# Will this change to a Trainium2 kernel pass its check?

The kernel runs 3 model parts in a row (pythia410, gru, glmedge) on the 8 cores of one Trainium2 chip. It is written with Tile and Bass and kept as a source tree under src/, which a build step joins into one file. The check builds it, runs it in the instruction-level simulator with the race detector on, and compares the outputs with a reference. The source before the change passes.

## The change

~~~diff
--- a/src/gru/config.py
+++ b/src/gru/config.py
@@ -1,6 +1,6 @@
 from src.common.names import ALL
 STEPS, B, KT = 8, 64, 8
-GROUPS = ((0, 1), (1, 3), (3, 5), (5, 7), (7, 8))
+GROUPS = ((0, 1), (1, 3), (3, 5), (5, 6), (6, 8))
 EPS = 1e-5
 N = "gru_"
 def spec():
--- a/src/pythia410/ln.py
+++ b/src/pythia410/ln.py
@@ -15,6 +15,7 @@
     _, r = rsqrt(dve, dve, m.rs[0:n, j:j + 1], m.mv[0:n, j, 1:2], EPS, [m.sc[0:n, i, j:j + 1] for i in range(3)])
     dve.wait(r)
     a = dve.mark(e.tensor_scalar(m.xh[0:n, j, :], x, m.mv[0:n, j, 0:1], m.rs[0:n, j:j + 1], op0=ALU.subtract, op1=ALU.mult))
+    yield 0.0
     bank = ring.take(pe)
     pe.wait(a, k.ready)
     tx = bank.bf16(BF16, KT, n)
--- a/src/schedule.py
+++ b/src/schedule.py
@@ -24,13 +24,16 @@
     loads.small(p, Q, w.pi)
     loads.up_weights(p, S, w.pi)
     loads.down_weights(p, S, w.pi)
-    run(norm(L, p, k, ring, w.X, 0))
+    A, B, C = norm(L, p, k, ring, w.X, 0), norm(L, p, k, ring, w.X, 1), qkv(L, p, k, ring, 0)
+    run(A)
     prepare.qkv(L, p, k, ring)
-    run(norm(L, p, k, ring, w.X, 1))
     prepare.angles(L, p, k, ring)
+    next(B)
+    next(C)
+    next(C)
+    prepare.constants(L, p, k)
     prepare.up(L, p, ring)
-    prepare.constants(L, p, k)
-    run(qkv(L, p, k, ring, 0), up(L, p, ring, 0))
+    run(B, C, up(L, p, ring, 0), attend.peaks(L, p, k, ring, 0), attend.peaks(L, p, k, ring, 1))
 def others(w):
     L, k, v, g, e = w.L, w.k, w.v, w.g, w.e
     e_prepare.tables(L, e)
@@ -45,15 +48,19 @@
     L, p, ring = w.L, w.p, w.ring
     yield from qkv(L, p, w.k, ring, c)
     yield from up(L, p, ring, c)
+    for t in (2 * c, 2 * c + 1):
+        yield from attend.peaks(L, p, w.k, ring, t)
 def back(w, c):
     L, p, ring = w.L, w.p, w.ring
-    for f in (attend.peaks, attend.shift, attend.weights, attend.mix):
+    for f in (attend.shift, attend.weights, attend.mix):
         for t in (2 * c, 2 * c + 1):
             yield from f(L, p, w.k, ring, t)
     yield from attend.turn_mix(L, p, w.k, ring, c)
     yield from down(L, p, ring, w.X, c)
-def whole(c):
-    return 5.8 + 0.36 * (4 * c + 3)
+def fronts(c):
+    return 7.8 + 0.13 * (4 * c + 3)
+def backs(c):
+    return 5.5 + 0.23 * (4 * c + 3)
 def close(w):
     for c in range(5):
         yield from total(w.L, w.p, w.k, w.ring, w.X, c, w.y0d)
@@ -69,9 +76,12 @@
         yield from g_mlp.widen(L, g, ring, w.X, s0, s1)
         yield from g_mlp.narrow(L, g, w.v, w.k, ring, w.X, w.y1d, w.e.yg[:], s0, s1)
 def glm_keys(w):
+    for q in range(2):
+        e_loads.keys(w.e, w.S, w.ei, q)
     for q in range(6):
-        e_loads.keys(w.e, w.S, w.ei, q)
         yield from e_prepare.keys(w.L, w.e, w.k, w.ring, q)
+        if q < 4:
+            e_loads.keys(w.e, w.S, w.ei, q + 2)
 def glm(w):
     L, e, k, ring = w.L, w.e, w.k, w.ring
     yield from e_project.rms(L, e, w.v, k, ring, w.pid, w.g.yg_in)
@@ -86,22 +96,20 @@
     begin(w)
     g_loads.recurrent(g, S, w.gi, w.pid)
     loads.columns(p, S, w.pi, w.pid)
-    C, G, R, K, E = close(w), gru_steps(w), gru_rows(w), glm_keys(w), glm(w)
-    F = 7.5
-    phase([(back(w, 0), whole(0)), (front(w, 1), F)], [(others(w), (6, 8, 9, 10))])
+    C, G, R, K, E, M = close(w), gru_steps(w), gru_rows(w), glm_keys(w), glm(w), g_prepare.mlp(w.L, g, w.v, w.ring)
+    def both(c):
+        return [(back(w, c), backs(c)), (front(w, c + 1), fronts(c + 1))]
+    phase(both(0), [(others(w), (5, 8, 9, 10))])
     g_loads.mlp(g, S, w.gi)
-    phase([(back(w, 1), whole(1)), (front(w, 2), F)],
-          [(C, (6, 7)), (G, (12, 12.2, 12.4, 13, 13)), (g_prepare.mlp(w.L, g, w.v, w.ring), (15,))])
+    phase(both(1), [(C, (5, 7)), (K, (8,)), (G, (11, 11.2, 11.4, 12, 12.5)), (M, (14,))])
     e_loads.values(e, S, w.ei)
-    phase([(back(w, 2), whole(2)), (front(w, 3), F)],
-          [(G, (0, 0.2, 0.4, 1, 1)), (C, (6, 7)), (R, (3, 9, 12, 14)), (K, (4, 16)), (G, (12, 12.2, 12.4, 13, 13)), (R, (18, 19))])
+    phase(both(2), [(G, (0, 0.2, 0.4, 1, 1.5)), (K, (3,)), (R, (4, 9, 11, 15)), (C, (5, 7)), (G, (11, 11.2, 11.4, 12, 12.5)), (K, (16,))])
     e_loads.kv_weights(e, S, w.ei)
     e_loads.q_weights(e, S, w.ei, p.xT_done[3])
-    phase([(back(w, 3), whole(3)), (front(w, 4), F)],
-          [(G, (0, 0.2, 0.4, 1, 1)), (C, (6, 7)), (R, (3, 9, 12, 14)), (K, (4, 9, 14, 18)), (G, (12, 12.2, 12.4, 13, 13)), (R, (18, 19))])
+    phase(both(3), [(G, (0, 0.2, 0.4, 1, 1.5)), (R, (0, 2)), (K, (2, 4, 6)), (R, (4, 9, 11, 15)), (C, (5, 7)), (G, (11, 11.2, 11.4, 12, 12.5))])
     e_loads.out_weights(e, S, w.ei, p.xT_done[4])
-    phase([(back(w, 4), whole(4))],
-          [(G, (0, 0.2, 0.4, 1, 1)), (C, (6, 7)), (R, (3, 6, 8, 10, 12, 12)), (G, (9, 9, 9, 9.5, 9.5)), (E, (6, 7, 7, 7, 7, 7, 7, 7, 9, 10, 11, 11, 12))])
-    phase([], [(C, (0.5,)), (G, (0, 0, 0, 1, 1)), (R, (2, 3, 4, 5, 6, 7)), (E, (2, 3, 4, 5, 6, 7)), (C, (5, 6))])
+    phase([(back(w, 4), backs(4))],
+          [(R, (0, 1)), (G, (0, 0.2, 0.4, 1, 1.5)), (C, (5, 6)), (E, (2, 3, 3, 3, 3, 3, 3, 3, 5, 5.5, 6, 7, 8)), (R, (4, 7, 8, 10)), (G, (8, 8.2, 8.4, 9, 9.5))])
+    phase([], [(R, (0, 1)), (E, (0, 1, 1)), (G, (2, 2, 2, 2, 2)), (C, (2.5,)), (R, (3, 4, 5, 6, 7, 8)), (E, (3, 3.5, 4, 5, 6, 7)), (C, (3.5, 6))])
     run(C, G, K, R, E)
 
~~~

## Review

The diff moves norm, qkv, peaks and key loads into new orders in src/schedule.py. What orders do the lines before the change set between norm, prepare, qkv, up and peaks?

~~~text
$ cat -n src/schedule.py | sed -n '1,80p'
1	from src.common.weave import phase, run
2	from src.glmedge import attend as e_attend
3	from src.glmedge import loads as e_loads
4	from src.glmedge import prepare as e_prepare
5	from src.glmedge import project as e_project
6	from src.glmedge.output import output
7	from src.gru import loads as g_loads
8	from src.gru import mlp as g_mlp
9	from src.gru import prepare as g_prepare
10	from src.gru import steps
11	from src.gru.config import GROUPS
12	from src.pythia410 import attend, loads, prepare
13	from src.pythia410.down import down
14	from src.pythia410.ln import norm
15	from src.pythia410.qkv import qkv
16	from src.pythia410.total import total
17	from src.pythia410.up import up
18	def begin(w):
19	    L, S, Q, k, p, ring = w.L, w.S, w.Q, w.k, w.p, w.ring
20	    loads.tokens(p, S, w.pi, w.pid, 0)
21	    loads.qkv_weights(p, S, w.pi)
22	    loads.tokens(p, S, w.pi, w.pid, 1)
23	    loads.vectors(p, Q, w.pi)
24	    loads.small(p, Q, w.pi)
25	    loads.up_weights(p, S, w.pi)
26	    loads.down_weights(p, S, w.pi)
27	    run(norm(L, p, k, ring, w.X, 0))
28	    prepare.qkv(L, p, k, ring)
29	    run(norm(L, p, k, ring, w.X, 1))
30	    prepare.angles(L, p, k, ring)
31	    prepare.up(L, p, ring)
32	    prepare.constants(L, p, k)
33	    run(qkv(L, p, k, ring, 0), up(L, p, ring, 0))
34	def others(w):
35	    L, k, v, g, e = w.L, w.k, w.v, w.g, w.e
36	    e_prepare.tables(L, e)
37	    g_loads.vectors(v, w.S, w.gi)
38	    e_loads.vectors(v, w.S, w.ei)
39	    e_loads.angles(e, w.S, w.ei)
40	    yield 0.0
41	    v.turn(L, w.ring.take(L.pe), k.ident, k.ready)
42	    yield from g_prepare.state(L, g, k, w.ring)
43	    yield from e_prepare.rotation(L, e, k)
44	def front(w, c):
45	    L, p, ring = w.L, w.p, w.ring
46	    yield from qkv(L, p, w.k, ring, c)
47	    yield from up(L, p, ring, c)
48	def back(w, c):
49	    L, p, ring = w.L, w.p, w.ring
50	    for f in (attend.peaks, attend.shift, attend.weights, attend.mix):
51	        for t in (2 * c, 2 * c + 1):
52	            yield from f(L, p, w.k, ring, t)
53	    yield from attend.turn_mix(L, p, w.k, ring, c)
54	    yield from down(L, p, ring, w.X, c)
55	def whole(c):
56	    return 5.8 + 0.36 * (4 * c + 3)
57	def close(w):
58	    for c in range(5):
59	        yield from total(w.L, w.p, w.k, w.ring, w.X, c, w.y0d)
60	def gru_steps(w):
61	    for s in range(8):
62	        yield from steps.drive(w.L, w.g, w.k, w.p.xg, w.p.xg_in, s)
63	        yield from steps.step(w.L, w.g, w.X, s)
64	def gru_rows(w):
65	    L, g, ring = w.L, w.g, w.ring
66	    for s0, s1 in GROUPS:
67	        yield from g_mlp.project(L, g, w.v, ring, w.X, w.p.odd, s0, s1)
68	        yield from g_mlp.norm(L, g, w.k, ring, s0, s1)
69	        yield from g_mlp.widen(L, g, ring, w.X, s0, s1)
70	        yield from g_mlp.narrow(L, g, w.v, w.k, ring, w.X, w.y1d, w.e.yg[:], s0, s1)
71	def glm_keys(w):
72	    for q in range(6):
73	        e_loads.keys(w.e, w.S, w.ei, q)
74	        yield from e_prepare.keys(w.L, w.e, w.k, w.ring, q)
75	def glm(w):
76	    L, e, k, ring = w.L, w.e, w.k, w.ring
77	    yield from e_project.rms(L, e, w.v, k, ring, w.pid, w.g.yg_in)
78	    yield from e_project.project(L, e, ring)
79	    yield from e_project.rotate(L, e, k, ring)
80	    yield from e_attend.scores(L, e, k, ring)
~~~

The old begin runs norm 0, prepare.qkv, norm 1, angles, up and constants before qkv 0, and old back ran attend.peaks for chunk c first. The change moves peaks into front(c+1), ahead of or beside back(c). Which tiles, with which semaphores and rotating slots, do peaks, shift, weights and mix in src/pythia410/attend.py use?

~~~text
$ cat -n src/pythia410/attend.py | sed -n '1,80p'
1	from src.common.names import ACT, ALU, AX, BF16, P
2	from src.common.pe import turn
3	from src.pythia410.config import SCALE
4	def peaks(L, m, k, ring, t):
5	    pe, dve, j, ts = L.pe, L.dve, t % 2, slice(t * P, (t + 1) * P)
6	    nk = (t + 1) * P
7	    n_c = -(-nk // 512)
8	    for h in range(2):
9	        for c in range(n_c):
10	            n = min(512, nk - c * 512)
11	            bank = ring.take(pe)
12	            s = bank.f32(n)
13	            pe.wait(m.qk_in[t])
14	            ins = pe.eng.matmul(s, m.qk[0:64, h, ts], m.qk[0:64, 2 + h, c * 512:c * 512 + n], start=True, stop=(c < n_c - 1))
15	            if c == n_c - 1:
16	                ins = pe.eng.matmul(s[:, n - P:n], k.ident[:], k.mask[:, 0, :], start=False, stop=True)
17	            a = pe.mark(ins)
18	            dve.wait(a, m.nm_free[j])
19	            if n_c == 1:
20	                b = dve.mark(dve.eng.tensor_reduce(m.nm[:, j, h:h + 1], s, axis=AX.X, op=ALU.max, negate=True))
21	            else:
22	                b = dve.mark(dve.eng.tensor_reduce(m.mx[:, j, h, c:c + 1], s, axis=AX.X, op=ALU.max))
23	            bank.free = (b,)
24	            yield 0.03 + n * 0.0005
25	        if n_c > 1:
26	            dve.wait(b)
27	            b = dve.mark(dve.eng.tensor_reduce(m.nm[:, j, h:h + 1], m.mx[:, j, h, 0:n_c], axis=AX.X, op=ALU.max, negate=True))
28	    m.nm_in[t] = b
29	def shift(L, m, k, ring, t):
30	    pe, act, j, ts = L.pe, L.act, t % 2, slice(t * P, (t + 1) * P)
31	    bank = ring.take(pe)
32	    pe.wait(m.nm_in[t])
33	    out = bank.bf16(BF16, P)[64:66, :]
34	    m.nm_free[j] = a = pe.mark(turn(pe, out, m.nm[:, j, :], k.ident))
35	    act.wait(a)
36	    m.nm_in[t] = act.mark(act.eng.copy(m.qk[64:66, 0:2, ts], out.unsqueeze(1).to_broadcast([2, 2, P])))
37	    bank.free = (m.nm_in[t],)
38	    yield 0.07
39	def weights(L, m, k, ring, t):
40	    pe, act, ts = L.pe, L.act, slice(t * P, (t + 1) * P)
41	    for h in range(2):
42	        slot = 2 * (t % 2) + h
43	        for j0 in range(0, t + 1, 4):
44	            jn = min(4, t + 1 - j0)
45	            bank = ring.take(pe)
46	            s = bank.f32(jn, P)
47	            pe.wait(m.nm_in[t], m.ones_in)
48	            for j in range(j0, j0 + jn):
49	                ins = pe.eng.matmul(s[:, j - j0, :], m.qk[0:66, 2 + h, j * P:(j + 1) * P], m.qk[0:66, h, ts], start=True, stop=(j != t))
50	                if j == t:
51	                    ins = pe.eng.matmul(s[:, j - j0, :], k.ident[:], k.mask[:, 1, :], start=False, stop=True)
52	            a = pe.mark(ins)
53	            act.wait(a, m.pT_free[slot])
54	            m.pT_in[slot] = act.mark(act.eng.activation(m.pT[:, slot, j0:j0 + jn, :], s, ACT.Exp, scale=SCALE))
55	            bank.free = (m.pT_in[slot],)
56	            yield 0.06 * jn
57	def mix(L, m, k, ring, t):
58	    pe, dve, r = L.pe, L.dve, t % 2
59	    bank = ring.take(pe)
60	    o = bank.f32(2, 65)
61	    for h in range(2):
62	        slot = 2 * r + h
63	        pe.wait(m.pT_in[slot], m.v_in[t], m.ones_in)
64	        for j in range(t + 1):
65	            ins = pe.eng.matmul(o[:, h, :], m.pT[:, slot, j, :], m.va[:, j, h, :], start=(j == 0), stop=(j == t))
66	        m.pT_free[slot] = a = pe.mark(ins)
67	        if h == 0:
68	            yield 0.055 * (t + 1)
69	    dve.wait(a)
70	    b = dve.mark(dve.eng.reciprocal(m.rc[:, r, :], o[:, :, 64]))
71	    dve.wait(b, m.mix_free[r])
72	    b = dve.mark(dve.eng.tensor_tensor(m.mix[:, r], o[:, :, 0:64], m.rc[:, r, :].unsqueeze(2).to_broadcast([P, 2, 64]), op=ALU.mult))
73	    bank.free = (b,)
74	    m.mix_in[t] = b
75	    yield 0.055 * (t + 1)
76	def turn_mix(L, m, k, ring, c):
77	    pe, dve = L.pe, L.dve
78	    bank = ring.take(pe)
79	    out = bank.bf16(BF16, 2, P)
80	    for j in range(2):
~~~

attend.py answers it: nm has slots j = t % 2; peaks on DVE waits nm_free[j], set in shift at line 34, so slot reuse depends on shift(t-2) being emitted before peaks(t). The hunk in ln.py adds a yield between xh and its turn, and begin leaves B suspended. What state, tile or value does norm hold across that yield?

~~~text
$ cat -n src/pythia410/ln.py | sed -n '1,45p'
1	from src.common.names import ALU, BF16, P
2	from src.common.norms import rsqrt
3	from src.common.pe import turn
4	from src.pythia410.config import EPS, KT, D
5	def norm(L, m, k, ring, X, j):
6	    pe, act, dve = L.pe, L.act, L.dve
7	    e, n = dve.eng, (P, 32)[j]
8	    x = m.xin[0:n, j, :]
9	    dve.wait(*m.x_in[j])
10	    e.bn_stats(m.st[0:n, j, 0, :], x[:, 0:512])
11	    a = dve.mark(e.bn_stats(m.st[0:n, j, 1, :], x[:, 512:1024]))
12	    dve.wait(a)
13	    a = dve.mark(e.bn_aggr(m.mv[0:n, j, :], m.st[0:n, j].rearrange("p a s -> p (a s)")))
14	    dve.wait(a)
15	    _, r = rsqrt(dve, dve, m.rs[0:n, j:j + 1], m.mv[0:n, j, 1:2], EPS, [m.sc[0:n, i, j:j + 1] for i in range(3)])
16	    dve.wait(r)
17	    a = dve.mark(e.tensor_scalar(m.xh[0:n, j, :], x, m.mv[0:n, j, 0:1], m.rs[0:n, j:j + 1], op0=ALU.subtract, op1=ALU.mult))
18	    bank = ring.take(pe)
19	    pe.wait(a, k.ready)
20	    tx = bank.bf16(BF16, KT, n)
21	    for i in range(KT):
22	        ins = turn(pe, tx[:, i, :], m.xh[0:n, j, i:D:KT], k.ident)
23	    b = pe.mark(ins)
24	    act.wait(b)
25	    chunks = range(4) if j == 0 else (4,)
26	    src = tx.rearrange("p k (c t) -> p c t k", t=32)
27	    for i, c in enumerate(chunks):
28	        sent = act.mark(act.eng.copy(m.xs[:, c], src[:, i]))
29	        m.xT_in[c], _ = X.xhat.gather(m.xT[c][:], m.xs[:, c], "R p t k -> S p R t k", sent)
30	    bank.free = (sent,)
31	    yield 0.3
~~~

The emission order of back and front inside a phase decides the nm slot hazard named from attend.py lines 18 and 34. The diff uses run and phase, which line 1 of src/schedule.py imports from src.common.weave. How does phase order the generators, and how does run treat one that is partly advanced?

~~~text
$ cat -n src/common/weave.py | sed -n '1,60p'
1	def run(*stages):
2	    for s in stages:
3	        for _ in s:
4	            pass
5	def phase(mains, timed=()):
6	    clock, rows = 0.0, [[chain, whole, 0.0] for chain, whole in mains]
7	    due = sorted(((t, n, chain) for n, (chain, times) in enumerate(timed) for t in times), key=lambda x: x[:2])
8	    while rows or due:
9	        if due and (not rows or due[0][0] <= clock):
10	            clock += next(due.pop(0)[2], 0.0)
11	            continue
12	        row = min(rows, key=lambda r: r[2] / r[1])
13	        cost = next(row[0], None)
14	        if cost is None:
15	            rows.remove(row)
16	        else:
17	            row[2] += cost
18	            clock += cost
~~~

ln.py holds m.xh live across the yield, while m.xin is last read at line 17 before it; weave.py shows run is sequential and phase picks the lowest ratio of cost to whole. Hazards so far: nm slots, xh, xin, st and sc bytes against what prepare writes while B is suspended. Where are these names of norm, and nm and mx of peaks, placed in src/?

~~~text
$ grep -rnE '\b(xh|xin|nm|mx|xs|yb|kraw|kin|keys_in|key_free|wst|odd|nm_free|nm_in|xhat)\b.*=|arena|[aA]rena\(|\.(put|at|alloc)\(' src
src/main.py:5:from src.common.arena import SIZE, Arena
src/main.py:19:CHANNELS = dict(xhat=5, part=2, odd=4, rows=5, state=2, x1=2, hid=2, yg=1, rows1=5, mix=1, y2=1)
src/main.py:28:    with nc.sbuf_tensor("arena", [P, SIZE // 2], BF16), ExitStack() as stack:
src/main.py:29:        A = Arena(nc, base)
src/main.py:35:        print("arena end", at, "of", SIZE)
src/gru/plan.py:12:def place(arena, at):
src/gru/plan.py:13:    t, end = arena.table("g", table(), at)
src/pythia410/total.py:16:        o = dve.mark(dve.eng.tensor_scalar(m.odd[:, c, :], s[:, 1:CH:2], m.bout[:], None, op0=ALU.add))
src/pythia410/plan.py:17:def place(arena, at):
src/pythia410/plan.py:18:    f, mid = arena.table("p", front(), at, (0, 4))
src/pythia410/plan.py:19:    b, end = arena.table("p", back(), mid, (0, 5))
src/pythia410/plan.py:20:    b["csr"] = arena.place("p_csr", (NT, 2, 1024), BF16, at=arena.at("p_part"), life=(0, 0))
src/pythia410/plan.py:22:        b[name] = arena.place("p_" + name, (P, 2, D), BF16, at=arena.at("p_pT") + 4096 * n, life=(0, 0))
src/pythia410/plan.py:26:    m.qb_free, m.qk_in, m.v_in, m.nm_in, m.nm_free, m.pT_in, m.pT_free = [None] * 2, {}, {}, {}, [None] * 2, {}, [None] * 4
src/pythia410/ln.py:17:    a = dve.mark(e.tensor_scalar(m.xh[0:n, j, :], x, m.mv[0:n, j, 0:1], m.rs[0:n, j:j + 1], op0=ALU.subtract, op1=ALU.mult))
src/pythia410/attend.py:20:                b = dve.mark(dve.eng.tensor_reduce(m.nm[:, j, h:h + 1], s, axis=AX.X, op=ALU.max, negate=True))
src/pythia410/attend.py:22:                b = dve.mark(dve.eng.tensor_reduce(m.mx[:, j, h, c:c + 1], s, axis=AX.X, op=ALU.max))
src/pythia410/attend.py:27:            b = dve.mark(dve.eng.tensor_reduce(m.nm[:, j, h:h + 1], m.mx[:, j, h, 0:n_c], axis=AX.X, op=ALU.max, negate=True))
src/pythia410/attend.py:28:    m.nm_in[t] = b
src/pythia410/attend.py:34:    m.nm_free[j] = a = pe.mark(turn(pe, out, m.nm[:, j, :], k.ident))
src/pythia410/attend.py:36:    m.nm_in[t] = act.mark(act.eng.copy(m.qk[64:66, 0:2, ts], out.unsqueeze(1).to_broadcast([2, 2, P])))
src/build.py:3:The modules import each other as usual, by full path: "from src.common.arena import place", "from src.common import arena".
src/glmedge/plan.py:13:def place(arena, at):
src/glmedge/plan.py:14:    t, end = arena.table("e", early(), at)
src/glmedge/plan.py:15:    t["wq"] = arena.place("e_wq", (P, KT, 512), BF16, arena.at("p_xT0"), (4, 9))
src/glmedge/plan.py:16:    t["wo"] = arena.place("e_wo", (P, KT, 256), BF16, arena.at("p_wup"), (5, 9))
src/glmedge/attend.py:33:    a = dve.mark(e.tensor_reduce(m.mx[:, 0:1], s, axis=AX.X, op=ALU.max, negate=True))
src/glmedge/attend.py:35:    a = dve.mark(e.tensor_scalar(m.mx[:, 1:2], m.mx[:, 0:1], SCALE, None, op0=ALU.mult))
src/glmedge/attend.py:37:    a = act.mark(act.eng.activation(m.p[:], s, ACT.Exp, bias=m.mx[:, 1:2], scale=SCALE, accum_out=m.den[:, 0:1]))
~~~

The same hazard list needs the other side, the files under src/ that hold the planning of memory and the prepare and load steps named in the diff. Which files exist that place memory for pythia410, gru and glmedge?

~~~text
$ wc -l src/*
    1 src/NAME
  206 src/build.py
   23 src/common/arena.py
   32 src/common/banks.py
   14 src/common/consts.py
   20 src/common/exchange.py
    6 src/common/fold.py
   21 src/common/lanes.py
    8 src/common/names.py
   25 src/common/norms.py
    7 src/common/pe.py
   12 src/common/stream.py
   26 src/common/vectors.py
   18 src/common/weave.py
   72 src/glmedge/attend.py
    7 src/glmedge/config.py
   19 src/glmedge/loads.py
   27 src/glmedge/output.py
   19 src/glmedge/plan.py
   40 src/glmedge/prepare.py
   50 src/glmedge/project.py
    7 src/gru/config.py
   15 src/gru/loads.py
   75 src/gru/mlp.py
   17 src/gru/plan.py
   29 src/gru/prepare.py
   40 src/gru/steps.py
   48 src/main.py
   87 src/pythia410/attend.py
   12 src/pythia410/config.py
   22 src/pythia410/down.py
   31 src/pythia410/ln.py
   22 src/pythia410/loads.py
   29 src/pythia410/plan.py
   51 src/pythia410/prepare.py
   32 src/pythia410/qkv.py
   12 src/pythia410/rope.py
   34 src/pythia410/total.py
   34 src/pythia410/up.py
  106 src/schedule.py
 1356 total
~~~

The grep showed src/pythia410/plan.py lines 20 to 22 laying p_csr over p_part and (P, 2, D) tiles over p_pT with step 4096, and plan.py line 26 starting the nm_free slots at None. Which names share bytes there, and is anything prepare or norm uses laid over a tile that live norm B still reads?

~~~text
$ cat -n src/pythia410/plan.py | sed -n '1,29p'
1	from types import SimpleNamespace
2	from src.common.names import BF16, CORES, F32, P
3	from src.pythia410.config import CH, CHUNKS, D, KT, NT, T
4	def front():
5	    tokens = [(f"xT{c}", (P, CORES, 32, KT), BF16, (0, c)) for c in range(CHUNKS)]
6	    return [*tokens, ("wqkv", (P, KT, 384), BF16), ("wup", (P, KT, 512), BF16), ("xb", (P, 2, 2, CH), BF16), ("sq", (P, 2, 2, CH), BF16), ("tn", (P, 2, 2, CH), BF16)]
7	def back():
8	    return [("bqkv", (P, 6, 64), F32), ("brow", (1, 3, P), BF16), ("bup", (P, 4), F32), ("bout", (P, 1), F32),
9	            ("vecb", (P, 38), BF16), ("vec", (P, 38), F32), ("cs", (P, 2, 8, NT), BF16), ("st", (P, 2, 2, 6), F32), ("mv", (P, 2, 2), F32), ("rs", (P, 2), F32), ("sc", (P, 3, 2), F32),
10	            ("fr", (P, 2, 4, 16), F32), ("m4", (P, 2, 4, 4, 8), F32), ("qb", (P, 2, 4, 64), BF16),
11	            ("wdn", (P, 4, D), BF16), ("wo", (P, D), BF16), ("qk", (66, 4, T), BF16), ("va", (P, NT, 2, 65), BF16),
12	            ("mx", (P, 2, 2, 4), F32), ("nm", (P, 2, 2), BF16), ("xs", (P, CHUNKS, 32, KT), BF16), ("pT", (P, 4, NT, P), BF16, (1, 5)), ("rc", (P, 2, 2), F32),
13	            ("mix", (P, 2, 2, 64), BF16), ("mixT", (P, 2, CH), BF16), ("hid", (P, 2, 4, CH), BF16),
14	            ("part", (P, CORES, CH), BF16, (1, 5)), ("recv", (P, CORES, CH), BF16),
15	            ("xc", (P, NT, P), BF16), ("y0T", (P, CH), BF16), ("odd", (P, 4, P), BF16), ("rowsT", (P, 2, P), BF16),
16	            ("xg", (P, CORES, 512), BF16)]
17	def place(arena, at):
18	    f, mid = arena.table("p", front(), at, (0, 4))
19	    b, end = arena.table("p", back(), mid, (0, 5))
20	    b["csr"] = arena.place("p_csr", (NT, 2, 1024), BF16, at=arena.at("p_part"), life=(0, 0))
21	    for n, name in enumerate(("xin", "xh")):
22	        b[name] = arena.place("p_" + name, (P, 2, D), BF16, at=arena.at("p_pT") + 4096 * n, life=(0, 0))
23	    m = SimpleNamespace(**f, **b)
24	    m.xT = [f[f"xT{c}"] for c in range(CHUNKS)]
25	    m.x_in, m.xT_in, m.xT_done = {}, {}, {}
26	    m.qb_free, m.qk_in, m.v_in, m.nm_in, m.nm_free, m.pT_in, m.pT_free = [None] * 2, {}, {}, {}, [None] * 2, {}, [None] * 4
27	    m.mix_free, m.mixT_in, m.mixT_free, m.xb_free, m.hid_in, m.hid_free = [None] * 2, {}, [None] * 2, [None] * 2, {}, [None] * 2
28	    m.part_in, m.part_sent, m.mix_in, m.recv_in, m.y_read, m.rows_sent, m.xg_in, m.rows_in = {}, None, {}, {}, None, None, {}, {}
29	    return m, mid, end
~~~

The other side of the suspended norm B is what is emitted meanwhile: the diff puts two steps of C, prepare.constants and prepare.up there, and prepare.angles just before next(B). Which tiles do these functions in src/pythia410/prepare.py read and write, and with which waits?

~~~text
$ cat -n src/pythia410/prepare.py | sed -n '1,51p'
1	from src.common.fold import fold
2	from src.common.names import ALU, BF16, P
3	from src.common.pe import chain, turn
4	from src.pythia410.config import KT, NT, T
5	def constants(L, m, k):
6	    g = L.pool.eng
7	    a = L.pool.mark(g.memset(m.va[:, :, :, 64:65], 1.0))
8	    L.pool.wait(k.ready, a)
9	    L.pool.wait(L.pool.mark(g.memset(m.qk[64:66, 2:4, :], 1.0)))
10	    m.ones_in = L.pool.mark(g.affine_select(m.qk[64:66, 2:4, :], m.qk[64:66, 2:4, :], pattern=[[-1, 2], [0, T]],
11	                                            compare_op=ALU.is_equal, fill=0.0, base=0, channel_multiplier=1))
12	    L.pool.wait(m.ones_in)
13	def angles(L, m, k, ring):
14	    pe, dve = L.pe, L.dve
15	    bank = ring.take(pe)
16	    pe.wait(k.ready, *m.csr_in)
17	    out = bank.bf16(BF16, 16, NT)
18	    for a in range(2):
19	        for n in range(8):
20	            ins = turn(pe, out[:, 8 * a + n, :], m.csr[:, a, n:1024:8], k.ident)
21	    a = pe.mark(ins)
22	    dve.wait(a)
23	    m.cs_in = dve.mark(dve.eng.tensor_copy(m.cs[:].rearrange("p a n t -> p (a n) t"), out))
24	    bank.free = (m.cs_in,)
25	def qkv(L, m, k, ring):
26	    pe, dve = L.pe, L.dve
27	    dve.wait(*m.vec_in)
28	    m.vec_ready = dve.mark(dve.eng.tensor_copy(m.vec[:], m.vecb[:]))
29	    bank = ring.take(pe)
30	    pe.wait(k.ready, *m.vec_in, *m.wqkv_in, *m.brow_ins)
31	    out = bank.f32(384)
32	    chain(pe, out, [(m.vecb[:, 8 + j:9 + j].to_broadcast([P, P]), m.wqkv[:, j, :]) for j in range(KT)], last=False)
33	    a = pe.mark(chain(pe, out, [(k.ones[0:1, :], m.brow[:].rearrange("o a p -> o (a p)"))], first=False))
34	    m.wqkv_ready = fold(dve, m.wqkv, m.vec[:, 0:KT], a, m.vec_ready)
35	    m.bqkv_in = dve.mark(dve.eng.tensor_copy(m.bqkv[:].rearrange("p a e -> p (a e)"), out))
36	    bank.free = (m.bqkv_in,)
37	def up(L, m, ring):
38	    pe, dve = L.pe, L.dve
39	    bank = ring.take(pe)
40	    pe.wait(*m.wup_in)
41	    out = bank.f32(4)
42	    for h in range(4):
43	        ins = chain(pe, out[:, h:h + 1], [(m.wup[:, j, h:512:4], m.vecb[:, 24 + j:25 + j]) for j in range(KT)])
44	    a = pe.mark(ins)
45	    dve.wait(a, m.vec_ready)
46	    b = dve.mark(dve.eng.tensor_tensor(m.bup[:], out, m.vec[:, 32:36], op=ALU.add))
47	    dve.eng.tensor_tensor(m.bout[:], m.vec[:, 36:37], m.vec[:, 37:38], op=ALU.add)
48	    bank.free = (b,)
49	    dve.wait(b)
50	    dve.eng.tensor_scalar(m.bup[:], m.bup[:], 0.5, None, op0=ALU.mult)
51	    m.wup_ready = fold(dve, m.wup, m.vec[:, 16:16 + KT], a, m.vec_ready)
~~~

The diff advances qkv C twice before norm B is finished and before prepare.constants and prepare.up. Which banks, tiles, gathers and semaphores does qkv take before its second yield, and what does it hold there?

~~~text
$ cat -n src/pythia410/qkv.py | sed -n '1,32p'
1	from src.common.names import ALU, BF16, P
2	from src.common.pe import chain, turn
3	from src.pythia410.config import KT
4	from src.pythia410.rope import rope
5	def qkv(L, m, k, ring, c):
6	    pe, act, dve = L.pe, L.act, L.dve
7	    add, ready = dve.eng.tensor_tensor, []
8	    for j in range(2):
9	        t = 2 * c + j
10	        bank = ring.take(pe)
11	        pe.wait(m.xT_in[c], m.wqkv_ready)
12	        m.wqkv_done = a = pe.mark(chain(pe, bank.f32(384), [(m.xT[c][:, 4 * j:4 * j + 4, :, i].rearrange("p r t -> p (r t)"), m.wqkv[:, i, :]) for i in range(KT)]))
13	        s = bank.f32(6, 64)
14	        dve.wait(a, m.qb_free[j], m.bqkv_in)
15	        r = dve.mark(add(m.fr[:, j], s[:, 0:4, 0:16], m.bqkv[:, 0:4, 0:16], op=ALU.add))
16	        q = dve.mark(add(m.qb[:, j, :, 16:64], s[:, 0:4, 16:64], m.bqkv[:, 0:4, 16:64], op=ALU.add))
17	        m.v_in[t] = dve.mark(add(m.va[:, t, :, 0:64], s[:, 4:6, :], m.bqkv[:, 4:6, :], op=ALU.add))
18	        bank.free = (m.v_in[t],)
19	        ready.append((q, rope(L.pool, m, t, j, r)))
20	        yield 1.5
21	    for j in range(2):
22	        t = 2 * c + j
23	        bank = ring.take(pe)
24	        pe.wait(*ready[j])
25	        tq = bank.bf16(BF16, 4, P)
26	        for i in range(4):
27	            ins = turn(pe, tq[0:64, i, :], m.qb[:, j, i, :], k.ident)
28	        m.qb_free[j] = b = pe.mark(ins)
29	        act.wait(b)
30	        m.qk_in[t] = act.mark(act.eng.copy(m.qk[0:64, :, t * P:(t + 1) * P], tq[0:64]))
31	        bank.free = (m.qk_in[t],)
32	        yield 0.25
~~~

plan.py lays xin and xh over pT and csr over part. PE runs B's turns before peaks 0, and weights on ACT waits a later PE mark, so xh closes; shift precedes the next peaks, so nm closes. Open: staging of the keys loaded two ahead, bank ring, GROUPS. What slots and waits has keys in src/glmedge/prepare.py?

~~~text
$ cat -n src/glmedge/prepare.py | sed -n '1,40p'
1	from src.common.names import ALU, BF16, P
2	from src.common.pe import turn
3	from src.glmedge.config import B, G
4	def tables(L, m):
5	    g, pool = L.pool.eng, L.pool
6	    a = [pool.mark(g.memset(m.swap[:], 0.0)), pool.mark(g.memset(m.one[:], 1.0)), pool.mark(g.memset(m.csb[:, 0:1], 1.0))]
7	    m.cs_clear = pool.mark(g.memset(m.csb[:, 1:2], 0.0))
8	    pool.wait(*a, m.cs_clear)
9	    g.affine_select(m.swap[:, :, 0], m.swap[:, :, 0], pattern=[[-2, 64]], compare_op=ALU.not_equal, fill=-1.0, base=-1, channel_multiplier=1)
10	    m.swap_in = pool.mark(g.affine_select(m.swap[:, :, 1], m.swap[:, :, 1], pattern=[[-2, 64]], compare_op=ALU.not_equal, fill=1.0, base=0, channel_multiplier=1))
11	    pool.wait(m.swap_in)
12	    pool.wait(pool.mark(g.memset(m.sel[:], 1.0)))
13	    pool.wait(pool.mark(g.affine_select(m.sel[:], m.sel[:], pattern=[[-G, B]], compare_op=ALU.is_ge, fill=0.0, base=0, channel_multiplier=1)))
14	    m.sel_in = pool.mark(g.affine_select(m.sel[:], m.sel[:], pattern=[[G, B]], compare_op=ALU.is_ge, fill=0.0, base=G - 1, channel_multiplier=-1))
15	    pool.wait(m.sel_in)
16	def rotation(L, m, k):
17	    dve = L.dve
18	    e = dve.eng
19	    dve.wait(*m.cs_in, m.swap_in, k.ready)
20	    e.tensor_copy(m.ident32[:], k.ident[:])
21	    a = dve.mark(e.tensor_copy(m.csf[:], m.csb[:]))
22	    dve.wait(a)
23	    a = dve.mark(e.tensor_scalar(m.rt[:], m.swap[:].rearrange("p i r -> p (i r)"), m.csf[:, 1:2], None, op0=ALU.mult))
24	    dve.wait(a)
25	    m.rt_in = dve.mark(e.scalar_tensor_tensor(m.rt[:], k.ident[:], m.csf[:, 0:1], m.rt[:], op0=ALU.mult, op1=ALU.add))
26	    yield 0.0
27	def keys(L, m, k, ring, q):
28	    pe, lane = L.pe, L.act if q % 2 else L.dve
29	    bank = ring.take(pe)
30	    pe.wait(m.kc_in[q], k.ready)
31	    out = bank.bf16(BF16, 8, P)
32	    for i in range(8):
33	        ins = turn(pe, out[:, i, :], m.kc[:, q % 2, i // 2, i % 2, :], k.ident)
34	    m.kc_free[q % 2] = a = pe.mark(ins)
35	    lane.wait(a)
36	    dst = m.kT[:, 4 * q:4 * q + 4].rearrange("p b j s -> p (b j) s")
37	    m.kT_in = lane.mark((lane.eng.copy if q % 2 else lane.eng.tensor_copy)(dst, out))
38	    m.kT_ins = getattr(m, "kT_ins", []) + [m.kT_in]
39	    bank.free = (m.kT_in,)
40	    yield 0.5
~~~

keys turns slot q % 2 of kc, which line 33 reads, and sets kc_free at line 34; those lines do not show who waits it. The six K steps of the new phases still emit all six turns. Open: the wait in the loader, the place of kc, the arena lives and the bank ring. Which lines of src/ set those?

~~~text
$ grep -rnE '\bkc\b|kc_free|kc_in|def (take|keys|place|table|put|load)|life|self\.(n|i|at|banks|free|slots|next|live|taken|order)\b|\.pop\(|yg_in|def early|assert' src
src/gru/mlp.py:63:        m.yg_in, m.yg_sent = X.yg.gather(yg, m.y1b[:, 0:48], "R p t -> S p R t", y)
src/gru/plan.py:4:def table():
src/gru/plan.py:12:def place(arena, at):
src/schedule.py:77:    yield from e_project.rms(L, e, w.v, k, ring, w.pid, w.g.yg_in)
src/common/arena.py:7:    def place(self, name, shape, dtype, at, life):
src/common/arena.py:12:            if at < hi and lo < at + size and first <= life[1] and life[0] <= last:
src/common/arena.py:14:        self.regions.append((name, at, at + size, life))
src/common/arena.py:18:    def table(self, prefix, rows, at, life=(0, 9)):
src/common/arena.py:21:            out[name] = self.place(f"{prefix}_{name}", shape, dtype, at, own[0] if own else life)
src/common/banks.py:4:        self.t, self.free = tensor, ()
src/common/banks.py:21:        self.banks, self.k = banks, 0
src/common/banks.py:22:    def take(self, pe):
src/common/banks.py:23:        for _ in self.banks:
src/common/banks.py:24:            bank = self.banks[self.k % len(self.banks)]
src/common/stream.py:5:    def load(self, dst, src, *after):
src/common/lanes.py:3:        self.eng, self.sem, self.n, self.seen, self.last = eng, tc.alloc_semaphore(f"lane_{name}"), 0, {}, -1
src/common/lanes.py:10:        self.n += 1
src/common/lanes.py:11:        return self.sem, self.n
src/common/weave.py:10:            clock += next(due.pop(0)[2], 0.0)
src/common/consts.py:2:def table():
src/common/vectors.py:4:def table():
src/common/vectors.py:8:        self.t, self.at, self.n, self.marks = t, {}, 0, []
src/common/vectors.py:9:    def load(self, stream, name, src):
src/common/vectors.py:11:        self.marks.append(stream.load(self.t.rows[self.n:self.n + n, :], src.rearrange("(k p) -> k p", p=P)))
src/common/vectors.py:12:        self.at[name] = self.n
src/common/vectors.py:13:        self.n += n
src/common/vectors.py:17:        out = bank.bf16(BF16, self.n)
src/common/vectors.py:18:        m = pe.mark(turn(pe, out, self.t.rows[0:self.n, :], ident))
src/common/vectors.py:20:        dve.mark(dve.eng.tensor_copy(self.t.col[:, 0:self.n], out))
src/common/vectors.py:21:        self.ready = dve.mark(dve.eng.tensor_copy(self.t.colb[:, 0:self.n], out))
src/common/vectors.py:24:        return self.t.col[:, self.at[name] + k:self.at[name] + k + n]
src/common/vectors.py:26:        return self.t.colb[:, self.at[name] + k:self.at[name] + k + n]
src/pythia410/plan.py:17:def place(arena, at):
src/pythia410/plan.py:20:    b["csr"] = arena.place("p_csr", (NT, 2, 1024), BF16, at=arena.at("p_part"), life=(0, 0))
src/pythia410/plan.py:22:        b[name] = arena.place("p_" + name, (P, 2, D), BF16, at=arena.at("p_pT") + 4096 * n, life=(0, 0))
src/build.py:27:        n = todo.pop()
src/build.py:87:            assert isinstance(n.ctx, ast.Load) and n.lineno == n.end_lineno, f"{at}: not supported"
src/build.py:158:def load(name):
src/build.py:181:    def place(name):
src/glmedge/project.py:5:def rms(L, m, v, k, ring, pid, yg_in):
(52 lines in all)
~~~

The diff changes GROUPS in src/gru/config.py and the places of the R and G steps, and schedule.py lines 66 to 70 pass s0 and s1 to four functions of g_mlp. How do those functions size, slot and free their tiles by s0 and s1, and how many yields does a group take, so that a project never precedes its steps?

~~~text
$ cat -n src/gru/mlp.py | sed -n '1,75p'
1	from src.common.names import ACT, ALU, P
2	from src.common.norms import rsqrt
3	from src.common.pe import chain
4	from src.gru.config import B, EPS, KT
5	def project(L, m, v, ring, X, odd, s0, s1):
6	    pe, dve, n = L.pe, L.dve, (s1 - s0) * B
7	    bank = ring.take(pe)
8	    pe.wait(m.h_in[s1], m.wo_in)
9	    out = bank.f32(s1 - s0, B)
10	    done = pe.mark(chain(pe, out, [(m.wo[:, i, :], m.hT[:, s0 + 1:s1 + 1, i, :]) for i in range(KT)]))
11	    dve.wait(done, v.ready, m.x1b_sent)
12	    x, x1 = odd.rearrange("p c t -> p (c t)")[:, s0 * B:s1 * B], m.x1[:, s0 * B:s1 * B]
13	    a = dve.mark(dve.eng.scalar_tensor_tensor(m.x1b[:, 0:n], bank.f32(n), v.f32("g_b_o"), x, op0=ALU.add, op1=ALU.add))
14	    b = dve.mark(dve.eng.scalar_tensor_tensor(x1, bank.f32(n), v.f32("g_b_o"), x, op0=ALU.add, op1=ALU.add))
15	    bank.free = (b,)
16	    m.xa_in, m.x1b_sent = X.x1.gather(m.xa[:, :, 0:n], m.x1b[:, 0:n], "R p t -> S p R t", a)
17	    yield 8 * (0.004 + n * 0.00047)
18	def norm(L, m, k, ring, s0, s1):
19	    pe, act, dve, n = L.pe, L.act, L.dve, (s1 - s0) * B
20	    bank = ring.take(pe)
21	    pe.wait(m.xa_in, k.ready)
22	    a = pe.mark(chain(pe, bank.f32(n), [(k.avg[:], m.xa[:, i, 0:n]) for i in range(KT)]))
23	    c, sq = m.cc[:, :, 0:n], m.sq[:, :, 0:n]
24	    dve.wait(a)
25	    a = dve.mark(dve.eng.tensor_tensor(c, m.xa[:, :, 0:n], bank.f32(n).unsqueeze(1).to_broadcast([P, KT, n]), op=ALU.subtract))
26	    bank.free = (a,)
27	    act.wait(a)
28	    b = act.mark(act.eng.square(sq, c))
29	    yield 8 * (0.004 + n * 0.00047)
30	    bank = ring.take(pe)
31	    pe.wait(b)
32	    b = pe.mark(chain(pe, bank.f32(n), [(k.avg[:], m.sq[:, i, 0:n]) for i in range(KT)]))
33	    dve.wait(b)
34	    read, r = rsqrt(dve, dve, m.rs[:, 2, 0:n], bank.f32(n), EPS, [m.rs[:, i, 0:n] for i in range(3)])
35	    bank.free = (read,)
36	    dve.wait(r)
37	    m.norm_in = dve.mark(dve.eng.tensor_tensor(sq, c, m.rs[:, 2, 0:n].unsqueeze(1).to_broadcast([P, KT, n]), op=ALU.mult))
38	    yield 8 * (0.004 + n * 0.00047)
39	def widen(L, m, ring, X, s0, s1):
40	    pe, act, n = L.pe, L.act, (s1 - s0) * B
41	    bank = ring.take(pe)
42	    pe.wait(m.norm_in, m.wup_ready)
43	    out = bank.f32(2, n)
44	    for u in range(2):
45	        ins = chain(pe, out[:, u, :], [(m.wup[:, i, u * P:(u + 1) * P], m.sq[:, i, 0:n]) for i in range(KT)])
46	    a = pe.mark(ins)
47	    act.wait(a, m.hid_sent)
48	    for u in range(2):
49	        ins = act.eng.activation(m.hid[:, u, 0:n], out[:, u, :], ACT.Relu, bias=m.bup[:, u:u + 1])
50	    a = act.mark(ins)
51	    bank.free = (a,)
52	    m.hg_in, m.hid_sent = X.hid.gather(m.hg[:, :, :, 0:n], m.hid[:, :, 0:n], "R p u t -> S p R u t", a)
53	    yield 16 * (0.004 + n * 0.00047)
54	def narrow(L, m, v, k, ring, X, y1d, yg, s0, s1):
55	    pe, act, dve, n = L.pe, L.act, L.dve, (s1 - s0) * B
56	    bank = ring.take(pe)
57	    pe.wait(m.hg_in, m.wdn_in)
58	    a = pe.mark(chain(pe, bank.f32(n), [(m.wdn[:, i, :], m.hg[:, i // 2, i % 2, 0:n]) for i in range(2 * KT)]))
59	    dve.wait(a, m.yg_sent, *getattr(m, "y1b_read", ()))
60	    y = dve.mark(dve.eng.scalar_tensor_tensor(m.y1b[:, 0:n], bank.f32(n), v.f32("g_b_mdown"), m.x1[:, s0 * B:s1 * B], op0=ALU.add, op1=ALU.add))
61	    bank.free = (y,)
62	    if s0 == 0:
63	        m.yg_in, m.yg_sent = X.yg.gather(yg, m.y1b[:, 0:48], "R p t -> S p R t", y)
64	    yield 16 * (0.004 + n * 0.00047)
65	    bank = ring.take(pe)
66	    pe.wait(y)
67	    out = bank.t[:, :].bitcast(m.y1b.dtype)[0:n, 0:P]
68	    b = pe.mark(pe.eng.transpose(out, m.y1b[:, 0:n], k.ident[:]))
69	    m.y1b_read = (b,)
70	    act.wait(b, m.rows_sent)
71	    r = act.mark(act.eng.copy(m.rows[0:n, :], out))
72	    bank.free = (r,)
73	    dst = y1d[s0 * B:s1 * B, :].rearrange("p (r c) -> p r c", c=P)
74	    m.rows_in, m.rows_sent = X.rows1.gather(dst, m.rows[0:n, :], "R p c -> S p R c", r)
75	    yield 0.07
~~~

mlp.py shows six yields a group (lines 17, 29, 38, 53, 64, 75), and project waits h_in[s1]. The grep was cut at 40 of 52 lines and did not show the kc_free wait in the loader, and of take it showed only the first lines; both stay open. What does the check of the changed kernel report?

## Verdict

1. The change suspends norm B after xh, starts qkv C early, moves peaks into front, loads keys two ahead, regroups GRU rows.
2. plan.py 20-22 lays xin and xh over pT and csr over part. ln.py 17-24: PE waits the xh mark, ACT waits B's turns. begin finishes B before peaks; weights (attend.py 53-54) writes pT on ACT after a later PE mark. Closed for xin and xh. csr is read by angles in begin; part's writer was not read.
3. Slot nm[j]: peaks waits nm_free[j] (attend.py 18), set by shift (34). weave.py 12 takes back first on a tie, then after qkv's cost 1.5 takes back again, so both shifts precede the next peaks. Closed.
4. run(B, C, ...) is sequential. C's first two steps read xT[0] and wqkv and wait xT_in[0] and wqkv_ready (qkv.py 11); constants writes va column 64 and qk rows 64-65, while qkv writes other columns and rows. Closed.
5. Rows: six yields a group. Four R steps, then 2, finish group 0, whose narrow sets yg_in (mlp.py 63) before E starts. project waits h_in[s1]; group (6, 8) falls in the final run after G. G's lists of five times, one or two a phase, match the old ones in number. Likely closed.
6. Keys: six K steps emit six turns; kc_free is set before load q+2 is issued. The loader's wait and the bank ring were not read, so both are open but likely guarded. The heaviest risk, xh under pT, comes out ordered.

Forecast: passes.

## The check

~~~text
tile_stack_pythia410_gru_glmedge.py: 38 modules, 1198 lines
Relative error of output 0 in the simulator: 3.752e-03
Relative error of output 1 in the simulator: 5.030e-03
Relative error of output 2 in the simulator: 5.991e-03
1 passed
~~~

## What the pass rests on

The changed kernel passed, which leaves the loader's wait unread. The change now issues the key load q + 2 at the K step after the turns of q, before the turns of q + 1, and it reuses slot q % 2 of kc. Does the keys loader in src/glmedge/loads.py wait for kc_free, and on which line?

~~~text
$ cat -n src/glmedge/loads.py | sed -n '1,19p'
1	from src.common.names import P
2	def vectors(v, stream, i):
3	    v.load(stream, "e_g_a", i["g_a"][:])
4	def angles(m, stream, i):
5	    m.cs_in = [stream.load(m.csb[r:64:2, a:a + 1], i[k].rearrange("o n -> n o"), m.cs_clear)
6	               for a, k in enumerate(("cos", "sin")) for r in range(2)]
7	def keys(m, stream, i, q):
8	    src = i["k_past"].rearrange("b o (s j) e -> s (b o) j e", s=P)[:, 4 * q:4 * q + 4]
9	    m.kc_in[q] = stream.load(m.kc[:, q % 2], src, m.kc_free[q % 2])
10	def values(m, stream, i):
11	    src = i["v_past"].rearrange("b o (s j) e -> s (b o) j e", s=P)
12	    m.vc_in = [stream.load(m.vc[:, 12 * a:12 * a + 12], src[:, 12 * a:12 * a + 12]) for a in range(2)]
13	def kv_weights(m, stream, i):
14	    m.wkv_in = [stream.load(m.wkv[:, :, a * P:(a + 1) * P], i[k].rearrange("(k p) c -> p k c", p=P)) for a, k in enumerate(("w_k", "w_v"))]
15	def q_weights(m, stream, i, *free):
16	    src = i["w_q"].rearrange("(k p) c -> p k c", p=P)
17	    m.wq_in = [stream.load(m.wq[:, 8 * a:8 * a + 8, :], src[:, 8 * a:8 * a + 8, :], *free) for a in range(2)]
18	def out_weights(m, stream, i, *free):
19	    m.wo_in = stream.load(m.wo[:], i["w_o"].rearrange("(k p) c -> p k c", p=P), *free)
~~~

The loader passes its order to a stream, and the earlier grep pointed to src/common/stream.py line 5, def load(self, dst, src, *after). What does load do with the after marks, and does the stream itself order two loads?

~~~text
$ cat -n src/common/stream.py | sed -n '1,12p'
1	class Stream:
2	    def __init__(self, tc, lane, name, depth):
3	        self.lane, self.k = lane, 0
4	        self.sems = [tc.alloc_semaphore(f"{name}{i}") for i in range(depth)]
5	    def load(self, dst, src, *after):
6	        turn, i = divmod(self.k, len(self.sems))
7	        self.k += 1
8	        self.lane.wait(*after)
9	        if turn:
10	            self.lane.wait((self.sems[i], 16 * turn))
11	        self.lane.eng.dma_start(out=dst, in_=src).then_inc(self.sems[i], 16)
12	        return self.sems[i], 16 * (turn + 1)
~~~

The marks of PE, such as kc_free, are made in src/common/lanes.py, where the grep showed lines 3, 10 and 11. How does a lane wait treat a mark that is None or already seen?

~~~text
$ cat -n src/common/lanes.py | sed -n '1,21p'
1	class Lane:
2	    def __init__(self, tc, eng, name):
3	        self.eng, self.sem, self.n, self.seen, self.last = eng, tc.alloc_semaphore(f"lane_{name}"), 0, {}, -1
4	    def mark(self, ins):
5	        at = int(ins.ins.name.split("-")[1])
6	        if at <= self.last:
7	            raise ValueError(f"{ins.ins.name} is marked behind I-{self.last}")
8	        self.last = at
9	        ins.then_inc(self.sem, 1)
10	        self.n += 1
11	        return self.sem, self.n
12	    def wait(self, *marks):
13	        for sem, n in filter(None, marks):
14	            if self.seen.get(sem.num, 0) < n:
15	                self.eng.wait_ge(sem, n)
16	                self.seen[sem.num] = n
17	class Lanes:
18	    def __init__(self, tc, name=""):
19	        nc = tc.nc
20	        for k, eng in (("pe", nc.tensor), ("act", nc.scalar), ("dve", nc.vector), ("pool", nc.gpsimd), ("sp", nc.sync)):
21	            setattr(self, k, Lane(tc, eng, name + k))
~~~

loads.py line 9 does pass kc_free[q % 2]; stream.py line 8 makes the stream's lane wait it, and line 10 adds only a wait on an earlier load of the same semaphore. lanes.py lines 13 and 14 skip None and marks already seen. Does the changed kernel lose its order between the turns of q and the load of q + 2 without that mark?

kc has two slots, and the change issues load q + 2 in glm_keys when the generator resumes after keys q. The mark kc_free[q % 2], set by the last turn of PE (prepare.py line 34), is what holds the load back until the turns have read the slot. Without it, the stream of loads waits at line 10 of stream.py for earlier loads, which says nothing of the reads of PE. Load 2 can then write slot 0 before or while PE reads keys 0, and the race detector should report the write against that read.

~~~diff
--- a/src/glmedge/loads.py
+++ b/src/glmedge/loads.py
@@ -6,7 +6,7 @@
                for a, k in enumerate(("cos", "sin")) for r in range(2)]
 def keys(m, stream, i, q):
     src = i["k_past"].rearrange("b o (s j) e -> s (b o) j e", s=P)[:, 4 * q:4 * q + 4]
-    m.kc_in[q] = stream.load(m.kc[:, q % 2], src, m.kc_free[q % 2])
+    m.kc_in[q] = stream.load(m.kc[:, q % 2], src)
 def values(m, stream, i):
     src = i["v_past"].rearrange("b o (s j) e -> s (b o) j e", s=P)
     m.vc_in = [stream.load(m.vc[:, 12 * a:12 * a + 12], src[:, 12 * a:12 * a + 12]) for a in range(2)]
~~~

The build should pass and the run should fail with a data race: the race detector likely reports a RaceCondition on e_kc between a key load's DMA write and the PE turns that read the same slot.

~~~text
tile_stack_pythia410_gru_glmedge.py: 38 modules, 1198 lines
E   concourse.bass_interp.WorkerRaceCondition: Worker process crashed during simulation: 1 (exit code 1), 2 (exit code 1), 3 (exit code 1), 4 (exit code 1), 5 (exit code 1), 6 (exit code 1), 7 (exit code 1), 8 (exit code 1)
E   Worker 1 raised bass_rust.RaceCondition: Single-core race (core 0)
E   WRITE(timed_kernel/e_kc_185) without proper synchronization with prior op WRITE(timed_kernel/e_kc_185) that updates w5 to 48, but this WRITE only waited on w5 >= 32. Both are SDMA packets (numbered per (queue, engine) ring, over the whole run, in the order their producers registered them): prior is packets on HWDGE queue of SP (qSPDynamicHW) engines 0,1,2,3,4,5,6,7,8,9,10,11,12,13,14,15 (#37 on engine 0); current is packets on HWDGE queue of SP (qSPDynamicHW) engines 0,1,2,3,4,5,6,7,8,9,10,11,12,13,14,15 (#41 on engine 0): same ring (engine 0), but no packet from #37 up to (not including) #41 carries DMB or WB, and a bit on the later packet itself orders nothing before it. Remedy: DMB or WB on the earlier packet (or one between them) if the producer can set it, else wait the earlier DMA's semaphore before issuing the later one.
E   Prior Instruction I-1134 :  SP DMACopy wait:S[w5]>=32 out=[dt.bfloat16@timed_kernel/e_kc_185_set:[[2048, 128], [256, 4], [1, 256]]] in=[dt.bfloat16@glmedge_k_past_set:[[256, 128], [32768, 4], [1, 256]]] queue=qSPDynamicHW mode=Copy oob_is_err=True cce_op=AluOpType.bypass single_packet=False ant_dge_precooked=True  update:S[w5]+=16 layer=timed_kernel
E   Current Instruction I-1492 :  SP DMACopy wait:S[w9]>=32 out=[dt.bfloat16@timed_kernel/e_kc_185_set:[[2048, 128], [256, 4], [1, 256]]] in=[dt.bfloat16@glmedge_k_past_set+262144:[[256, 128], [32768, 4], [1, 256]]] queue=qSPDynamicHW mode=Copy oob_is_err=True cce_op=AluOpType.bypass single_packet=False ant_dge_precooked=True  update:S[w9]+=16 layer=timed_kernel
E   Prior WRITE AP: PhysicalAccessPattern(ap=[[2048, 128], [256, 4], [1, 256]], offset=0, dtype=dt.bfloat16, dynamic_ap_info=None, memref='timed_kernel/e_kc_185', memsetref='timed_kernel/e_kc_185_set', shape_register=None, bass_ap=None)
E   Current WRITE AP: PhysicalAccessPattern(ap=[[2048, 128], [256, 4], [1, 256]], offset=0, dtype=dt.bfloat16, dynamic_ap_info=None, memref='timed_kernel/e_kc_185', memsetref='timed_kernel/e_kc_185_set', shape_register=None, bass_ap=None)
E   Shadow view of prior WRITE:622
E   Shadow view of current WRITE:622
E   Prior Instruction Traceback:
E     File "test_sim_stack_pythia410_gru_glmedge.py", line 1161, in test_tile_stack_pythia410_gru_glmedge
E       _rtest()
E     File "test_sim_stack_pythia410_gru_glmedge.py", line 867, in test_tile_stack_pythia410_gru_glmedge
E       _ret = tile_stack_pythia410_gru_glmedge_kernel(tc, ins, outs)
E     File "src/main.py:44, in tile_stack_pythia410_gru_glmedge_kernel
E       schedule__everything(w)
E     File "src/schedule.py:104, in schedule__everything
E       common_weave__phase(both(1), [(C, (5, 7)), (K, (8,)), (G, (11, 11.2, 11.4, 12, 12.5)), (M, (14,))])
E     File "src/common/weave.py:10, in common_weave__phase
E       clock += next(due.pop(0)[2], 0.0)
E     File "src/schedule.py:80, in schedule__glm_keys
E       glmedge_loads__keys(w.e, w.S, w.ei, q)
E     File "src/glmedge/loads.py:9, in glmedge_loads__keys
E       m.kc_in[q] = stream.load(m.kc[:, q % 2], src)
E     File "src/common/stream.py:11, in load
E       self.lane.eng.dma_start(out=dst, in_=src).then_inc(self.sems[i], 16)
E   Current Instruction Traceback:
E     File "test_sim_stack_pythia410_gru_glmedge.py", line 1161, in test_tile_stack_pythia410_gru_glmedge
E       _rtest()
E     File "test_sim_stack_pythia410_gru_glmedge.py", line 867, in test_tile_stack_pythia410_gru_glmedge
E       _ret = tile_stack_pythia410_gru_glmedge_kernel(tc, ins, outs)
E     File "src/main.py:44, in tile_stack_pythia410_gru_glmedge_kernel
E       schedule__everything(w)
E     File "src/schedule.py:106, in schedule__everything
E       common_weave__phase(both(2), [(G, (0, 0.2, 0.4, 1, 1.5)), (K, (3,)), (R, (4, 9, 11, 15)), (C, (5, 7)), (G, (11, 11.2, 11.4, 12, 12.5)), (K, (16,))])
E     File "src/common/weave.py:10, in common_weave__phase
E       clock += next(due.pop(0)[2], 0.0)
E     File "src/schedule.py:84, in schedule__glm_keys
E       glmedge_loads__keys(w.e, w.S, w.ei, q + 2)
E     File "src/glmedge/loads.py:9, in glmedge_loads__keys
...
E     File "src/common/stream.py:11, in load
E       self.lane.eng.dma_start(out=dst, in_=src).then_inc(self.sems[i], 16)
E   caused by RuntimeError: in instruction I-1492: OpDebugInfo(OpDebugInfoData { op_name: None, tensorizer_id: None, filename: Some("tile_stack_pythia410_gru_glmedge.py"), lineno: Some(123), bass_funcname: Some("common_stream__Stream.load"), kernel_name: Some("test_tile_stack_pythia410_gru_glmedge:timed_kernel"), 
E   (The other workers' errors are in this exception's `raised`, and on stderr.)
1 failed
~~~

## Why

In the changed kernel, glm_keys issues load q + 2 after the turns of q, into the same slot of kc. The load waits kc_free (src/glmedge/loads.py line 9), which PE marks at its last turn; PE waited kc_in[q] before the turns, so the mark also covers the earlier load. Without that wait the run failed with a RaceCondition on e_kc. The runs do not isolate the xh, nm or GROUPS orders.

The try's forecast slipped on the pair: it named a write against PE's reads, but the report names two DMA writes, I-1134 updating w5 to 48 and I-1492 waiting w9 >= 32.

In these runs the two-slot kc held where a load reusing a slot waited the mark of that slot's last turns, and the changed kernel failed without that wait.

Read before the verdict: src/schedule.py:1-80, src/pythia410/attend.py:1-80, src/pythia410/ln.py:1-45, src/common/weave.py:1-60, src/pythia410/plan.py:1-29, src/pythia410/prepare.py:1-51, src/pythia410/qkv.py:1-32, src/glmedge/prepare.py:1-40, src/gru/mlp.py:1-75.
